# Will this change to a Trainium2 kernel pass its check?

The kernel runs 3 model parts in a row (amd135, samvit, qwen05) on the 8 cores of one Trainium2 chip. It is written with Tile and Bass and kept as a source tree under src/, which a build step joins into one file. The check builds it, runs it in the instruction-level simulator with the race detector on, and compares the outputs with a reference. The source before the change passes.

## The change

~~~diff
--- a/src/amd135/feed.py
+++ b/src/amd135/feed.py
@@ -13,14 +13,18 @@
         k.nc.tensor.wait_ge(s.summed, i + 1)
         norm.flip_blocks(k, sb.xn, i, FLIP[i])
     norm.keep_warm(k, 3, 6)
+    def wide(n, i):
+        name, signal = (("gate", s.gate_done), ("up", s.up_done))[i]
+        c = slice(512 * n, 512 * n + 512)
+        mlp.expand(k, n, lambda b: w[f"{name}{b // 2}"][:, b % 2, c], EXPAND[n % 2][i], signal, n == 0 and i == 0)
     def both(n):
-        for i, (name, signal) in enumerate((("gate", s.gate_done), ("up", s.up_done))):
-            c = slice(512 * n, 512 * n + 512)
-            mlp.expand(k, n, lambda b: w[f"{name}{b // 2}"][:, b % 2, c], EXPAND[n % 2][i], signal, n == 0 and i == 0)
+        wide(n, 0)
+        wide(n, 1)
     def down(n):
         mlp.contract(k, n, w[f"down{n}"], n == PIECES - 1)
-    both(0)
-    both(1)
+    for i in range(2):
+        wide(0, i)
+        wide(1, i)
     mlp.flip_hid(k, 0)
     both(2)
     down(0)
--- a/src/schedule.py
+++ b/src/schedule.py
@@ -87,25 +87,26 @@
         prologue(k, now(a0, "k"), now(a0, "q v"))
         k.odd = nc.sync.partition_id() % 2
         stream.small(k, "masks", s.masks, consts.half_masks(k))
-        stream.start(k, "stream", now(a0, "o"))
+        stream.start(k, "stream", now(a0, "o gate0"))
         transformer(
             k, (lambda: amd_heads.run(k, 0, a0), lambda: amd_attend.run(k, 0), lambda: amd_feed.run(k, 0, a0, False)),
-            ([], behind(s.scored, 1, now(a0, "gate0 gate1 gate2 up0 up1")),
-             behind(s.joined, 2, now(a0, "up2 down0 down1 down2 down3")), now(a1, "k q v o gate0 gate1 gate2")),
+            ([], behind(s.scored, 1, now(a0, "gate1 gate2 up0 up1")),
+             behind(s.joined, 2, now(a0, "up2 down0 down1 down2 down3")), now(a1, "k q v o gate0")),
             after=lambda: later_tables(k),
         )
         transformer(
             k, (lambda: amd_heads.run(k, 1, a1), lambda: amd_attend.run(k, 1), lambda: amd_feed.run(k, 1, a1, True)),
-            ([], behind(s.scored, 13, now(a1, "up0 up1 up2 down0")),
-             behind(s.joined, 4, now(a1, "down1 down2 down3")), now(w, "k q v o up0 up1 up2")),
+            ([], behind(s.scored, 13, now(a1, "gate1 gate2 up0 up1")),
+             behind(s.joined, 4, now(a1, "up2 down0 down1 down2 down3")), now(w, "k q v")),
             waiting=lambda: later_columns(k),
         )
         stream.small(k, "cache", s.cached, qwen_loads.cache_keys(k))
+        stream.start(k, "stream", now(w, "o up0"))
         transformer(
-            k, (lambda: sam_heads.run(k, w), lambda: sam_attend.run(k), None), ([], behind(s.scored, 25, now(w, "up3 up4 up5 down0"))),
-            shared=[k.sb.gather], waiting=lambda: qwen_cache.run(k), beside=lambda cc: exchange.gather_rows(k, cc, exchange.SLOTS, k.sb.xb[:]), between=lambda: store(k, outs[0]),
+            k, (lambda: sam_heads.run(k, w), lambda: sam_attend.run(k), None), ([], behind(s.scored, 25, now(w, "up1 up2 up3"))),
+            shared=[k.sb.gather], waiting=lambda: qwen_cache.run(k), beside=lambda cc: exchange.gather_rows(k, cc, exchange.SLOTS, k.sb.xb[:]),
         )
-        decode(k, w, behind(s.joined, 6, now(w, "down1 down2 down3 down4 down5")))
+        decode(k, w, behind(s.joined, 6, now(w, "down0 up4 down1 up5 down2 down3 down4 down5")))
 def decode(k, sam, loads):
     nc, q = k.nc, open_plan(k)
     w = qwen_loads.pieces(k)
@@ -113,6 +114,7 @@
         for t in (q.q_blocks, q.tile_max):
             nc.gpsimd.memset(t[:], 0.0)
         stream.start(k, "stream", loads)
+        store(k, k.outs[0])
         sam_feed.run(k, sam)
         stream.start(k, "stream", [(w[n], None, 0) for n in ("qkv", "past_v")])
         for n in ("gate", "up"):
~~~

## Review

The change moves weight loads between stream starts and moves store in src/schedule.py and rewrites both() in src/amd135/feed.py. How does transformer order the loads and the store in src/schedule.py?

~~~text
$ cat -n src/schedule.py | sed -n '1,80p'
1	from types import SimpleNamespace
2	from concourse import mybir
3	from src.common import attention, consts, exchange, stream
4	from src.common.arena import open_arena
5	from src.common.signals import open_signals
6	from src.amd135 import attend as amd_attend
7	from src.amd135 import config as amd_config
8	from src.amd135 import feed as amd_feed
9	from src.amd135 import heads as amd_heads
10	from src.amd135 import loads as amd_loads
11	from src.samvit import attend as sam_attend
12	from src.samvit import config as sam_config
13	from src.samvit import feed as sam_feed
14	from src.samvit import heads as sam_heads
15	from src.samvit import loads as sam_loads
16	from src.qwen05 import attend as qwen_attend
17	from src.qwen05 import cache as qwen_cache
18	from src.qwen05 import feed as qwen_feed
19	from src.qwen05 import last as qwen_last
20	from src.qwen05 import loads as qwen_loads
21	from src.qwen05 import project as qwen_project
22	from src.qwen05.plan import open_plan
23	IN_ORDER = {mybir.EngineType.PE, mybir.EngineType.DVE, mybir.EngineType.SP, mybir.EngineType.Pool}
24	def gains_late(ins):
25	    sam = [(ins[f"samvit_{n}"][:], at) for n, at in (("g_a", sam_config.GAIN_A), ("b_a", sam_config.BIAS_A), ("g_m", sam_config.GAIN_M), ("b_m", sam_config.BIAS_M))]
26	    return [(src, at - 24) for src, at in sam + qwen_loads.vectors(ins)]
27	def prologue(k, first, rest):
28	    nc, sb, ins = k.nc, k.sb, k.ins
29	    nc.sync.dma_start(out=sb.xb[:], in_=ins["amd135_x"][:, :])
30	    consts.load_tables(k)
31	    for _, out, src in consts.gain_rows(sb.gains_raw, [(ins["amd135_g_a"][:, :], 0), (ins["amd135_g_m"][:, :], 12)]):
32	        nc.sync.dma_start(out=out, in_=src)
33	    stream.start(k, "stream", first)
34	    nc.sync.dma_start(out=sb.cos[:, 0, :], in_=ins["amd135_cos"][:, :])
35	    nc.sync.dma_start(out=sb.sin[:, 1, :], in_=ins["amd135_sin"][:, :])
36	    stream.start(k, "stream", rest)
37	    attention.prepare(k)
38	    nc.vector.memset(sb.ones_f[:], 1.0)
39	    nc.vector.memset(sb.gains_late[:], 0.0)
40	    nc.vector.tensor_copy(sb.x[:], sb.xb[:])
41	    consts.gains_to_columns(k, sb.gains_raw, 24, 0, 5)
42	    nc.scalar.copy(sb.cos[:, 1, :], sb.cos[:, 0, :])
43	    nc.scalar.mul(sb.sin[:, 0, :], sb.sin[:, 1, :], -1.0)
44	def later_tables(k):
45	    sb = k.sb
46	    late = consts.gain_rows(sb.gains_late, gains_late(k.ins)) + qwen_loads.turn_rows(k, sb.gains_late)
47	    stream.small(k, "late", k.s.late, late + sam_loads.bias_rows(k) + sam_loads.position_biases(k))
48	def later_columns(k):
49	    consts.gains_to_columns(k, k.sb.gains_late, 50, 24, 5)
50	    qwen_loads.turn_matrix(k)
51	    sam_loads.scale_positions(k)
52	def store(k, out):
53	    k.nc.sync.dma_start(out=out[:, :].rearrange("(r p) f -> p r f", r=8), in_=k.sb.gather[:])
54	def transformer(k, stages, loads, shared=(), beside=None, waiting=None, after=None, between=None):
55	    heads, attend, feed = stages
56	    with exchange.open_attention(k, shared) as cc:
57	        stream.start(k, "stream", loads[0])
58	        heads()
59	        exchange.send_heads(k, cc)
60	        if beside:
61	            beside(cc)
62	        if waiting:
63	            waiting()
64	        stream.start(k, "stream", loads[1])
65	        if after:
66	            after()
67	        attend()
68	        exchange.send_full_mix(k, cc)
69	        exchange.send_half_mix(k, cc)
70	    if between:
71	        between()
72	    if feed:
73	        stream.start(k, "stream", loads[2])
74	        feed()
75	        stream.start(k, "stream", loads[3])
76	def run(tc, ins, outs):
77	    nc = tc.nc
78	    arena = open_arena(nc)
79	    k = SimpleNamespace(tc=tc, nc=nc, ins=ins, outs=outs, arena=arena, sb=arena.sb, banks=arena.banks, whole=arena.whole, s=open_signals(tc))
80	    a0, a1, w = amd_loads.pieces(k, 0), amd_loads.pieces(k, 1), sam_loads.pieces(k)
~~~

transformer starts loads[0] before heads, loads[1] before attend, loads[2] before feed, loads[3] after feed; between ran after the exchange context closed. The rest of run and decode was not in those lines. What do behind and now build, and what does decode do before and after the moved store?

~~~text
$ cat -n src/schedule.py | sed -n '80,150p'
80	    a0, a1, w = amd_loads.pieces(k, 0), amd_loads.pieces(k, 1), sam_loads.pieces(k)
81	    s = k.s
82	    def now(w, names):
83	        return [(w[n], None, 0) for n in names.split()]
84	    def behind(signal, count, loads):
85	        return [(loads[0][0], signal, count)] + loads[1:]
86	    with tc.manual_schedule(engines=IN_ORDER):
87	        prologue(k, now(a0, "k"), now(a0, "q v"))
88	        k.odd = nc.sync.partition_id() % 2
89	        stream.small(k, "masks", s.masks, consts.half_masks(k))
90	        stream.start(k, "stream", now(a0, "o"))
91	        transformer(
92	            k, (lambda: amd_heads.run(k, 0, a0), lambda: amd_attend.run(k, 0), lambda: amd_feed.run(k, 0, a0, False)),
93	            ([], behind(s.scored, 1, now(a0, "gate0 gate1 gate2 up0 up1")),
94	             behind(s.joined, 2, now(a0, "up2 down0 down1 down2 down3")), now(a1, "k q v o gate0 gate1 gate2")),
95	            after=lambda: later_tables(k),
96	        )
97	        transformer(
98	            k, (lambda: amd_heads.run(k, 1, a1), lambda: amd_attend.run(k, 1), lambda: amd_feed.run(k, 1, a1, True)),
99	            ([], behind(s.scored, 13, now(a1, "up0 up1 up2 down0")),
100	             behind(s.joined, 4, now(a1, "down1 down2 down3")), now(w, "k q v o up0 up1 up2")),
101	            waiting=lambda: later_columns(k),
102	        )
103	        stream.small(k, "cache", s.cached, qwen_loads.cache_keys(k))
104	        transformer(
105	            k, (lambda: sam_heads.run(k, w), lambda: sam_attend.run(k), None), ([], behind(s.scored, 25, now(w, "up3 up4 up5 down0"))),
106	            shared=[k.sb.gather], waiting=lambda: qwen_cache.run(k), beside=lambda cc: exchange.gather_rows(k, cc, exchange.SLOTS, k.sb.xb[:]), between=lambda: store(k, outs[0]),
107	        )
108	        decode(k, w, behind(s.joined, 6, now(w, "down1 down2 down3 down4 down5")))
109	def decode(k, sam, loads):
110	    nc, q = k.nc, open_plan(k)
111	    w = qwen_loads.pieces(k)
112	    with exchange.open_exchange(k, [q.rows_in, q.messages, q.parts, k.sb.gather], 4) as cc:
113	        for t in (q.q_blocks, q.tile_max):
114	            nc.gpsimd.memset(t[:], 0.0)
115	        stream.start(k, "stream", loads)
116	        sam_feed.run(k, sam)
117	        stream.start(k, "stream", [(w[n], None, 0) for n in ("qkv", "past_v")])
118	        for n in ("gate", "up"):
119	            nc.vector.memset(w[n][:, :, 608:640], 0.0)
120	        stream.start(k, "stream", [(w[n], None, 0) for n in ("o", "gate", "up", "down")])
121	        exchange.send(cc, 0, q.rows_in[:], k.sb.xb[1:32:2, :], "R (S b) f -> S b R f", q.rows_in[:])
122	        qwen_project.run(k, q, w)
123	        exchange.gather_rows(k, cc, 3, k.sb.xb[:])
124	        qwen_attend.run(k, q, w)
125	        exchange.send(cc, 1, q.messages[:].rearrange("p r a n -> p r (a n)"), q.message[:].rearrange("p a n -> p (a n)"), "R p f -> S p R f", q.messages[:], repeat=True)
126	        qwen_feed.run(k, q, w)
127	        exchange.send(cc, 2, q.parts[:], q.part[:], "R p f -> S p R f", q.parts[:], repeat=True)
128	        stream.pause(k, "pause", k.s.q_dve, 30)
129	        store(k, k.outs[1])
130	        qwen_last.run(k, q)
131	    nc.sync.dma_start(out=k.outs[2][:, :], in_=q.y[:])
~~~

The store of sb.gather now follows the opening of decode's exchange. When does src/common/exchange.py tell other cores that gather may be overwritten?

~~~text
$ cat -n src/common/exchange.py | sed -n '1,80p'
1	from src.common.kinds import CORES
2	GROUP = [list(range(CORES))]
3	SLOTS = 4
4	def open_exchange(k, shared, sems):
5	    return k.tc.collective(replica_groups=GROUP, shared_outs=[t[:] for t in shared], sems=sems)
6	def open_attention(k, more=()):
7	    sb = k.sb
8	    return open_exchange(k, [sb.kq, sb.vals, sb.mixF, sb.mixH, *more], SLOTS + len(more))
9	def send(cc, slot, out, src, pattern, acquire, repeat=False):
10	    how = {"repeat": pattern} if repeat else {"rearrange": pattern}
11	    inc = cc.remote_dma_broadcast_einops(out, src, remote_sem=cc.sems[slot], **how)
12	    cc.wait_inc(cc.sems[slot], inc, acquire=[acquire])
13	def send_heads(k, cc):
14	    sb = k.sb
15	    send(cc, 0, sb.kq[0:64], sb.send_kq[:], "R p S f -> S p R f", sb.kq[:])
16	    send(cc, 1, sb.vals[:], sb.send_v[:], "R p S f -> S p R f", sb.vals[:])
17	def send_full_mix(k, cc):
18	    send(cc, 2, k.sb.mixF[:], k.sb.mix_full[:], "R p S f -> S p R f", k.sb.mixF[:])
19	def send_half_mix(k, cc):
20	    send(cc, 3, k.sb.mixH[:], k.sb.mix_half[:], "R p S f -> S p R f", k.sb.mixH[:])
21	def gather_rows(k, cc, slot, src):
22	    send(cc, slot, k.sb.gather[:], src, "R p f -> S p R f", k.sb.gather[:], repeat=True)
~~~

exchange.py lines 4 and 5 pass gather to tc.collective as shared_outs, and gather_rows broadcasts into sb.gather; no handshake is written in those lines. The store moved inside decode's collective could follow the release of gather to other cores. What do the docs say of shared_outs and of the ready signal?

~~~text
$ grep -rnE 'ready signal|shared_outs|entry barrier' docs/trainium-docs
(library or docs, not printed)
~~~

Line 87 of 02-tile.md, among the printed matches, says that a signal that allows other cores' writes into a tile must list it, for a collective through shared_outs. Which code in lib/concourse issues that signal and builds its list?

~~~text
$ grep -rnE 'barrier_signals|release=\[|outs_release|def _?collective\b|TileCollectiveContext\(' lib/concourse
(library or docs, not printed)
~~~

The grep pointed to lib/concourse/tile.py line 2436, where barrier_signals starts as an empty list, and line 2518, where each signal is appended. Which tensors and points in program order does that signal wait for, and is it emitted when the collective opens?

~~~text
$ cat -n lib/concourse/tile.py | sed -n '2462,2540p'
(library or docs, not printed)
~~~

Lines 2480 to 2492, for a group that is no HBM pair, as here with 8 cores, emit the signal at opening with release of the shared tensors, so a store traced later is not covered by it; what else could order it against a peer's gather write stays open. The other hazard is PSUM banks and counts in src/amd135/feed.py. Which banks and signals does each expand name?

~~~text
$ cat -n src/amd135/feed.py | sed -n '1,60p'
1	from src.common import attention, mlp, norm, outproj
2	from src.common.mlp import DOWN, EXPAND, FLIP
3	from src.amd135.config import EPS, GAIN_M, PIECES, WIDTH
4	def pe(k, w):
5	    s, sb = k.s, k.sb
6	    outproj.flip_full(k)
7	    outproj.join(k, w["o"], (0, 1, 2, 3))
8	    norm.keep_warm(k, 8, 6)
9	    outproj.flip_half(k)
10	    outproj.join(k, w["o"], (4, 5), None)
11	    norm.keep_warm(k, 3, 6)
12	    for i in range(2):
13	        k.nc.tensor.wait_ge(s.summed, i + 1)
14	        norm.flip_blocks(k, sb.xn, i, FLIP[i])
15	    norm.keep_warm(k, 3, 6)
16	    def both(n):
17	        for i, (name, signal) in enumerate((("gate", s.gate_done), ("up", s.up_done))):
18	            c = slice(512 * n, 512 * n + 512)
19	            mlp.expand(k, n, lambda b: w[f"{name}{b // 2}"][:, b % 2, c], EXPAND[n % 2][i], signal, n == 0 and i == 0)
20	    def down(n):
21	        mlp.contract(k, n, w[f"down{n}"], n == PIECES - 1)
22	    both(0)
23	    both(1)
24	    mlp.flip_hid(k, 0)
25	    both(2)
26	    down(0)
27	    mlp.flip_hid(k, 1)
28	    both(3)
29	    mlp.flip_hid(k, 2)
30	    down(1)
31	    down(2)
32	    mlp.flip_hid(k, 3)
33	    down(3)
34	def act(k, st):
35	    nc, s, sb = k.nc, k.s, k.sb
36	    outproj.mix_operand(k, nc.scalar.copy, nc.scalar.wait_ge, 0)
37	    outproj.mix_operand(k, nc.scalar.copy, nc.scalar.wait_ge, 1)
38	    nc.scalar.wait_ge(s.widened, 2)
39	    norm.square(k, sb.x[:], sb.hid[:].rearrange("p a f -> p (a f)")[:, 0:768], st)
40	    nc.scalar.wait_ge(s.scaled, 1)
41	    for n in range(PIECES):
42	        mlp.bend_gate(k, n, st[:, 3:4])
43	        if n:
44	            mlp.hid_out(k, n - 1)
45	    mlp.hid_out(k, PIECES - 1)
46	def dve(k, st, gain, last):
47	    nc, s, sb = k.nc, k.s, k.sb
48	    outproj.add_residual(k, sb.xn, (0, 1), s.joined, 1, s.summed)
49	    for i in range(2):
50	        norm.gain_blocks(k, sb.hT2, gain, i, FLIP[i])
51	    outproj.add_residual(k, sb.x, (0, 1), s.joined, 1, s.widened)
52	    nc.vector.wait_ge(s.scaled, 1)
53	    for n in range(PIECES):
54	        mlp.gate_times_up(k, n, st[:, 4:5])
55	    outproj.add_residual(k, sb.xb, DOWN, s.down_done, 2 * PIECES - 1, s.next_in)
56	    if not last:
57	        outproj.add_residual(k, sb.x, DOWN, s.down_done, 2 * PIECES - 1, s.next_x)
58	def run(k, layer, w, last):
59	    s, sb, bank = k.s, k.sb, k.whole
60	    st, gain = sb.stats_m, sb.gains[:, GAIN_M[layer] : GAIN_M[layer] + 6]
~~~

The source of src/amd135/feed.py imports mlp and uses EXPAND, gate_done and up_done. How do expand, bend_gate, gate_times_up and flip_hid count in src/common/mlp.py?

~~~text
$ cat -n src/common/mlp.py | sed -n '1,70p'
1	from src.common.kinds import ACT, BF, OP
2	EXPAND, FLIP, DOWN = ((2, 3), (0, 1)), (4, 5), (6, 7)
3	def expand(k, n, rhs, bank, signal, first_waits, row=None):
4	    nc, sb, s = k.nc, k.sb, k.s
5	    if n == 1:
6	        nc.tensor.wait_ge(s.widened, 2)
7	    if n >= 2:
8	        nc.tensor.wait_ge(s.hid_done, n - 1)
9	    for b in range(6):
10	        if first_waits and b in (0, 3):
11	            nc.tensor.wait_ge(s.operand, 1 + b // 3)
12	        last = nc.tensor.matmul(k.banks[bank], lhsT=sb.hT2[:, b, :], rhs=rhs(b), start=b == 0, stop=b == 5 and row is None)
13	    if row is not None:
14	        p, c = row
15	        last = nc.tensor.matmul(k.banks[bank], lhsT=sb.ones[p : p + 1, :], rhs=sb.rows[p : p + 1, c : c + 512], start=False, stop=True)
16	    last.then_inc(signal, 1)
17	def flip_hid(k, n):
18	    nc, sb, s = k.nc, k.sb, k.s
19	    nc.tensor.wait_ge(s.hid_done, n + 1)
20	    if n >= 2:
21	        nc.tensor.wait_ge(s.hid_ready, n - 1)
22	    ps = k.banks[FLIP[n % 2]][:, 0:256].bitcast(BF)
23	    for b in range(4):
24	        last = nc.tensor.transpose(ps[:, b * 128 : b * 128 + 128], sb.hid[:, n % 2, b * 128 : b * 128 + 128], sb.ident)
25	    last.then_inc(s.hid_flipped, 1)
26	def contract(k, n, w, last_piece, row=None):
27	    nc, sb, s = k.nc, k.sb, k.s
28	    nc.tensor.wait_ge(s.hid_ready, n + 1)
29	    for i, bank in enumerate(DOWN):
30	        c = slice(i * 384, i * 384 + 384)
31	        for b in range(4):
32	            last = nc.tensor.matmul(
33	                k.banks[bank][:, 0:384], lhsT=sb.hidT[:, n % 3, b, :], rhs=w[:, b, c],
34	                start=n == 0 and b == 0, stop=last_piece and b == 3 and row is None,
35	            )
36	        if last_piece and row is not None:
37	            p, at = row
38	            last = nc.tensor.matmul(k.banks[bank][:, 0:384], lhsT=sb.ones[p : p + 1, :], rhs=sb.rows[p : p + 1, at + c.start : at + c.stop], start=False, stop=True)
39	        last.then_inc(s.down_done, 1)
40	def bend_gate(k, n, half_scale):
41	    nc, sb, s = k.nc, k.sb, k.s
42	    nc.scalar.wait_ge(s.gate_done, n + 1)
43	    if n >= 2:
44	        nc.scalar.wait_ge(s.hid_done, n - 1)
45	    nc.scalar.activation(sb.gated[:, n % 2, :], k.banks[EXPAND[n % 2][0]], ACT.Tanh, scale=half_scale).then_inc(s.bent, 1)
46	def hid_out(k, n):
47	    nc, sb, s = k.nc, k.sb, k.s
48	    nc.scalar.wait_ge(s.hid_flipped, n + 1)
49	    ps = k.banks[FLIP[n % 2]][:, 0:256].bitcast(BF)
50	    nc.scalar.copy(sb.hidT[:, n % 3].rearrange("p b t -> p (b t)"), ps).then_inc(s.hid_ready, 1)
51	def gate_times_up(k, n, half_square):
52	    nc, sb, s = k.nc, k.sb, k.s
53	    g, u = (k.banks[b] for b in EXPAND[n % 2])
54	    t = sb.gated[:, n % 2, :]
55	    nc.vector.wait_ge(s.bent, n + 1)
56	    nc.vector.scalar_tensor_tensor(t, t, 1.0, g, OP.add, OP.mult).then_inc(s.bent_twice, 1)
57	    nc.vector.wait_ge(s.bent_twice, n + 1)
58	    nc.vector.wait_ge(s.up_done, n + 1)
59	    if n >= 2:
60	        nc.vector.wait_ge(s.hid_flipped, n - 1)
61	    nc.vector.scalar_tensor_tensor(sb.hid[:, n % 2, :], t, half_square, u, OP.mult, OP.mult).then_inc(s.hid_done, 1)
~~~

EXPAND gives banks 2 and 3 for even n and 0 and 1 for odd n, so the four expands of n 0 and 1 take four distinct banks. mlp.py lines 5 to 8 and 41 to 58 close the expand order: wait widened 2 guards banks 0 and 1, and PE raises gate_done and up_done in order. For gather: which Pool instructions stand in src/, so that a peer's gather send could wait behind rows_in?

~~~text
$ grep -rnE 'gpsimd|wait_inc|block_collective|add_manual_dep|issue_after|Pool' src
src/qwen05/project.py:35:    nc.gpsimd.wait_ge(s.q_act, 2)
src/qwen05/project.py:36:    nc.gpsimd.tensor_tensor(st[:, 2:3], st[:, 0:1], st[:, 1:2], OP.add).then_inc(s.q_pool, 1)
src/qwen05/project.py:37:    nc.gpsimd.wait_ge(s.q_pool, 1)
src/qwen05/project.py:38:    nc.gpsimd.tensor_scalar(st[:, 3:4], st[:, 2:3], 1.0 / WIDTH, EPS, OP.mult, OP.add).then_inc(s.q_pool, 1)
src/qwen05/project.py:39:    nc.gpsimd.wait_ge(s.q_pool, 2)
src/qwen05/project.py:40:    nc.gpsimd.tensor_tensor(st[:, 4:5], st[:, 3:4], sb.minus_half[0:OWN], OP.pow).then_inc(s.q_pool, 1)
src/qwen05/project.py:41:    nc.gpsimd.wait_ge(s.q_pool, 3)
src/qwen05/project.py:42:    nc.gpsimd.tensor_scalar(q.scale_diag[:], sb.ident[0:OWN, 0:OWN], st[:, 4:5], None, OP.mult).then_inc(s.q_pool, 1)
src/qwen05/attend.py:44:    nc.gpsimd.wait_ge(s.q_dve, 17)
src/qwen05/attend.py:45:    nc.gpsimd.tensor_tensor(q.sum[:, 4:6], q.sum[:, 2:4], sb.minus_half[:].to_broadcast([128, 2]), OP.pow).then_inc(s.q_pool, 1)
src/schedule.py:23:IN_ORDER = {mybir.EngineType.PE, mybir.EngineType.DVE, mybir.EngineType.SP, mybir.EngineType.Pool}
src/schedule.py:114:            nc.gpsimd.memset(t[:], 0.0)
src/common/norm.py:9:    nc.gpsimd.wait_ge(s.squared, 1)
src/common/norm.py:10:    nc.gpsimd.tensor_scalar(st[:, 1:2], st[:, 0:1], 1.0 / width, eps, OP.mult, OP.add).then_inc(s.pool_step, 1)
src/common/norm.py:11:    nc.gpsimd.wait_ge(s.pool_step, 1)
src/common/norm.py:12:    last = nc.gpsimd.tensor_tensor(st[:, 2:3], st[:, 1:2], k.sb.minus_half[0:n], OP.pow)
src/common/norm.py:15:        nc.gpsimd.wait_ge(s.pool_step, 2)
src/common/norm.py:16:        nc.gpsimd.tensor_scalar(st[:, 3:4], st[:, 2:3], 0.5, None, OP.mult).then_inc(s.pool_step, 1)
src/common/norm.py:17:        nc.gpsimd.wait_ge(s.pool_step, 3)
src/common/norm.py:18:        last = nc.gpsimd.tensor_tensor(st[:, 4:5], st[:, 3:4], st[:, 2:3], OP.mult)
src/common/norm.py:40:    nc.gpsimd.wait_ge(s.squared, 1)
src/common/norm.py:41:    nc.gpsimd.tensor_scalar(st[:, 14:15], st[:, 13:14], eps, None, OP.add).then_inc(s.pool_step, 1)
src/common/norm.py:42:    nc.gpsimd.wait_ge(s.pool_step, 1)
src/common/norm.py:43:    nc.gpsimd.tensor_tensor(st[:, 15:16], st[:, 14:15], k.sb.minus_half[:], OP.pow).then_inc(s.scaled, 1)
src/common/attention.py:121:    k.nc.gpsimd.wait_ge(k.s.scaled, 1)
src/common/attention.py:122:    k.nc.gpsimd.memset(k.sb.queries[64:65], 0.0).then_inc(k.s.cleared, 1)
src/common/attention.py:140:    nc.gpsimd.memset(sb.kq[64:128], 0.0)
src/common/attention.py:141:    nc.gpsimd.memset(sb.kq[64:65, :, 0:256], 1.0)
src/common/exchange.py:12:    cc.wait_inc(cc.sems[slot], inc, acquire=[acquire])
~~~

project.py line 35 shows a Pool wait on q_act ahead of the second gather send, so a peer's send likely follows the arrival of rows_in; whether a core's own rows_in send waits for its store is open. Where do the docs describe DMA completion semaphores and their sharing?

~~~text
$ grep -rnE '[Cc]ompletion semaphore|DMA-complete|DMASW|DMAHW|sem_round|same semaphore' docs/trainium-docs/programming-models/02-tile.md
(library or docs, not printed)
~~~

The grep pointed to 02-tile.md line 114: by default SP's DMAs draw on eight completion semaphores together with ACT's, and collective sends draw on another four together with signals sent as DMAs, so sharing likely does not tie a send to the store. A tie from the store to a core's rows_in send could come through what writes sb.xb. What do the sections of src/samvit/feed.py wait for and list?

~~~text
$ cat -n src/samvit/feed.py | sed -n '1,80p'
1	from src.common import mlp, norm, outproj
2	from src.common.kinds import ACT, BF
3	from src.common.mlp import DOWN, EXPAND, FLIP
4	from src.samvit.config import BIAS_M, EPS, GAIN_M, PIECES, ROW_UP, ROWS
5	def pe(k, w):
6	    s, sb = k.s, k.sb
7	    outproj.flip_full(k)
8	    outproj.join(k, w["o"], (0, 1, 2, 3))
9	    norm.keep_warm(k, 8, 6)
10	    outproj.flip_half(k)
11	    outproj.join(k, w["o"], (4, 5), ROWS["o"])
12	    norm.keep_warm(k, 12, 6)
13	    for i in range(2):
14	        k.nc.tensor.wait_ge(s.centered, i + 1)
15	        norm.flip_blocks(k, sb.xn, i, FLIP[i])
16	    def up(n):
17	        mlp.expand(k, n, lambda b: w[f"up{n}"][:, b, :], EXPAND[n % 2][0], s.up_done, n == 0, ROW_UP[n])
18	    def down(n):
19	        mlp.contract(k, n, w[f"down{n}"], n == PIECES - 1, ROWS["down"])
20	    up(0)
21	    up(1)
22	    for n in range(3):
23	        mlp.flip_hid(k, n)
24	        up(n + 2)
25	        down(n)
26	    mlp.flip_hid(k, 3)
27	    up(5)
28	    mlp.flip_hid(k, 4)
29	    down(3)
30	    down(4)
31	    mlp.flip_hid(k, 5)
32	    down(5)
33	def act(k):
34	    nc, s, sb = k.nc, k.s, k.sb
35	    outproj.mix_operand(k, nc.scalar.copy, nc.scalar.wait_ge, 0)
36	    outproj.mix_operand(k, nc.scalar.copy, nc.scalar.wait_ge, 1)
37	    for n in range(PIECES):
38	        nc.scalar.wait_ge(s.up_done, n + 1)
39	        if n >= 2:
40	            nc.scalar.wait_ge(s.hid_flipped, n - 1)
41	        nc.scalar.activation(sb.hid[:, n % 2, :], k.banks[EXPAND[n % 2][0]], ACT.Gelu_apprx_tanh).then_inc(s.hid_done, 1)
42	def dve(k, st, gain, bias):
43	    nc, s, sb = k.nc, k.s, k.sb
44	    outproj.add_residual(k, sb.x, (0, 1), s.joined, 1, s.widened)
45	    nc.vector.wait_ge(s.widened, 2)
46	    norm.moments(k, sb.x, st)
47	    norm.center(k, sb.x, sb.xn, st)
48	    for i in range(2):
49	        norm.gain_bias_blocks(k, sb.hT2, gain, bias, i, FLIP[i])
50	    for n in range(PIECES):
51	        nc.vector.wait_ge(s.hid_flipped, n + 1)
52	        ps = k.banks[FLIP[n % 2]][:, 0:256].bitcast(BF)
53	        nc.vector.tensor_copy(sb.hidT[:, n % 3].rearrange("p b t -> p (b t)"), ps).then_inc(s.hid_ready, 1)
54	    outproj.add_residual(k, sb.xb, DOWN, s.down_done, 2 * PIECES - 1, s.next_in)
55	def run(k, w):
56	    s, sb, bank = k.s, k.sb, k.whole
57	    st = sb.stats_m
58	    gain, bias = (sb.gains[:, c : c + 6] for c in (GAIN_M, BIAS_M))
59	    done = {
60	        (s.mix_flipped, 2): [sb.mixF[:], sb.mixH[:]],
61	        (s.mix_ready, 2): [],
62	        (s.joined, 2): [sb.mixT[:], w["o"][:]],
63	        (s.widened, 2): [],
64	        (s.aggregated, 2): [], (s.squared, 1): [], (s.scaled, 1): [sb.minus_half[:]], (s.pool_step, 1): [],
65	        (s.centered, 2): [st[:]],
66	        (s.flipped, 2): [sb.xn[:]],
67	        (s.operand, 2): [sb.gains[:]],
68	        (s.up_done, PIECES): [w[f"up{n}"][:] for n in range(PIECES)] + [sb.hT2[:]],
69	        (s.hid_done, PIECES): [bank[0], bank[2]],
70	        (s.hid_flipped, PIECES): [sb.hid[:], sb.tables[:]],
71	        (s.hid_ready, PIECES): [bank[4], bank[5]],
72	        (s.down_done, 2 * PIECES): [w[f"down{n}"][:] for n in range(PIECES)] + [sb.hidT[:], sb.rows[:], sb.ones[:]],
73	        (s.next_in, 2): [sb.x[:], sb.xb[:], bank[6], bank[7]],
74	    }
75	    with k.tc.tile_critical(name="sam_feed", done=done):
76	        pe(k, w)
77	        act(k)
78	        norm.deviation_scale(k, st, EPS)
79	        dve(k, st, gain, bias)
~~~

The other end of a possible chain lies in src/qwen05/project.py. What do its instructions read ahead of the Pool wait at line 35?

~~~text
$ cat -n src/qwen05/project.py | sed -n '1,80p'
1	from src.common.kinds import ACT, BF, OP
2	from src.qwen05.config import BIAS, BLOCKS, EPS, GAIN_A, OWN, QKV_BLOCKS, WIDTH
3	def columns(k, at, n):
4	    return k.sb.gains[:, at : at + n].unsqueeze(2).to_broadcast([128, n, OWN])
5	def pe(k, q, w):
6	    nc, sb, s, bank = k.nc, k.sb, k.s, k.banks
7	    flip = bank[0][:, 0:6].bitcast(BF)
8	    for b in range(6):
9	        last = nc.tensor.transpose(flip[:, 2 * b : 2 * b + 2], q.rows_in[:, 0, 128 * b : 128 * b + 128], sb.ident[0:OWN, 0:OWN])
10	    last.then_inc(s.q_pe, 1)
11	    nc.tensor.wait_ge(s.q_dve, 2)
12	    for f in range(QKV_BLOCKS):
13	        for b in range(BLOCKS):
14	            last = nc.tensor.matmul(bank[1][:, 2 * f : 2 * f + 2], lhsT=w["qkv"][:, b, 128 * f : 128 * f + 128], rhs=q.hT[:, b, :], start=b == 0, stop=b == BLOCKS - 1)
15	    last.then_inc(s.q_pe, 1)
16	    nc.tensor.wait_ge(s.q_pool, 4)
17	    nc.tensor.matmul(bank[2][:, 0:2], lhsT=sb.ones_f[0:OWN, :], rhs=q.scale_diag[:], start=True, stop=True).then_inc(s.q_pe, 1)
18	    nc.tensor.wait_ge(s.q_dve, 5)
19	    nc.tensor.matmul(bank[3][:, 0:16], lhsT=sb.turn[:], rhs=q.qkvT[:, 0:8, :], start=True, stop=True).then_inc(s.q_pe, 1)
20	def act(k, q):
21	    nc, s, bank = k.nc, k.s, k.banks
22	    flat = q.rows_in[:, 0, :]
23	    nc.scalar.activation(q.squares[:], flat, ACT.Square, accum_out=q.scale[:, 0:1]).then_inc(s.q_act, 1)
24	    nc.scalar.wait_ge(s.q_act, 1)
25	    nc.scalar.activation(q.squares[:, 0:128], flat[:, 0:128], ACT.Square, accum_out=q.scale[:, 1:2]).then_inc(s.q_act, 1)
26	    nc.scalar.wait_ge(s.q_dve, 2)
27	    flip = bank[0][:, 0:6].bitcast(BF).rearrange("p (b t) -> p b t", t=2)
28	    nc.scalar.copy(q.xT[:, 0:6, :], flip)
29	    nc.scalar.copy(q.xT[:, 6, :], flip[:, 0, :]).then_inc(s.q_act, 1)
30	    nc.scalar.wait_ge(s.q_dve, 8)
31	    new = bank[3][:, 14:16].unsqueeze(2).to_broadcast([128, OWN, 128])
32	    nc.scalar.copy(q.new_k[:], new).then_inc(s.q_act, 1)
33	def pool(k, q):
34	    nc, sb, s, st = k.nc, k.sb, k.s, q.scale
35	    nc.gpsimd.wait_ge(s.q_act, 2)
36	    nc.gpsimd.tensor_tensor(st[:, 2:3], st[:, 0:1], st[:, 1:2], OP.add).then_inc(s.q_pool, 1)
37	    nc.gpsimd.wait_ge(s.q_pool, 1)
38	    nc.gpsimd.tensor_scalar(st[:, 3:4], st[:, 2:3], 1.0 / WIDTH, EPS, OP.mult, OP.add).then_inc(s.q_pool, 1)
39	    nc.gpsimd.wait_ge(s.q_pool, 2)
40	    nc.gpsimd.tensor_tensor(st[:, 4:5], st[:, 3:4], sb.minus_half[0:OWN], OP.pow).then_inc(s.q_pool, 1)
41	    nc.gpsimd.wait_ge(s.q_pool, 3)
42	    nc.gpsimd.tensor_scalar(q.scale_diag[:], sb.ident[0:OWN, 0:OWN], st[:, 4:5], None, OP.mult).then_inc(s.q_pool, 1)
43	def dve(k, q):
44	    v, g, s, bank = k.nc.vector, k.sb.gains, k.s, k.banks
45	    flip = bank[0][:, 0:6].bitcast(BF).rearrange("p (b t) -> p b t", t=2)
46	    v.wait_ge(s.q_pe, 1)
47	    v.tensor_tensor(q.hT[:, 0:6, :], flip, columns(k, GAIN_A, 6), OP.mult).then_inc(s.q_dve, 1)
48	    v.tensor_scalar(q.hT[:, 6, :], flip[:, 0, :], g[:, GAIN_A + 6 : GAIN_A + 7], None, OP.mult).then_inc(s.q_dve, 1)
49	    v.wait_ge(s.q_pe, 3)
50	    v.tensor_copy(q.scale_all[:], bank[2][:, 0:2]).then_inc(s.q_dve, 1)
51	    v.wait_ge(s.q_dve, 3)
52	    raw = bank[1][:, 0:18].rearrange("p (f t) -> p f t", t=2)
53	    v.tensor_tensor(q.scaled[:], raw, q.scale_all[:].unsqueeze(1).to_broadcast([128, QKV_BLOCKS, OWN]), OP.mult).then_inc(s.q_dve, 1)
54	    v.wait_ge(s.q_dve, 4)
55	    v.tensor_tensor(q.qkvT[:], q.scaled[:], columns(k, BIAS, QKV_BLOCKS), OP.add).then_inc(s.q_dve, 1)
56	    v.wait_ge(s.q_pe, 4)
57	    turned = bank[3][:, 0:16].rearrange("p (b t) -> p t b", t=2)
58	    lo, hi = slice(0, 64), slice(64, 128)
59	    v.tensor_copy(q.q_blocks[lo, :, 0:7:2], turned[lo, :, 0:4])
60	    v.tensor_copy(q.q_blocks[lo, :, 1:7:2], turned[hi, :, 0:3]).then_inc(s.q_dve, 1)
61	    v.tensor_copy(q.q_blocks[hi, :, 7:14:2], turned[hi, :, 3:7]).then_inc(s.q_dve, 1)
62	    v.tensor_copy(q.q_blocks[hi, :, 8:14:2], turned[lo, :, 4:7]).then_inc(s.q_dve, 1)
63	def run(k, q, w):
64	    sb, s, bank = k.sb, k.s, k.whole
65	    done = {
66	        (s.q_pe, 4): [w["qkv"][:], sb.ones_f[:], sb.tables[:], sb.turn[:]],
67	        (s.q_act, 4): [q.rows_in[:], q.squares[:], q.xT[:], q.new_k[:], bank[0], bank[2]],
68	        (s.q_pool, 4): [sb.minus_half[:], q.scale[:]],
69	        (s.q_dve, 8): [t[:] for t in (q.hT, q.scale_all, q.scaled, q.qkvT, q.q_blocks, q.scale_diag, sb.gains)] + [bank[0], bank[2]],
70	    }
71	    with k.tc.tile_critical(name="project", done=done):
72	        pe(k, q, w)
73	        act(k, q)
74	        pool(k, q)
75	        dve(k, q)
~~~

samvit/feed.py line 54 passes xb and next_in to outproj.add_residual, line 73 lists xb under next_in in done, and project.py lines 23 to 35 put a Pool wait behind rows_in; those lines read no gather, so nothing in them ties the store to the rows_in send. Does the run report a race on gather?

## Verdict

1. The change regroups expands and weight loads, and moves store(outs[0]), a DMA read of sb.gather, from before decode's open_exchange into its body (schedule.py lines 106, 112, 115).
2. Expand order: EXPAND gives four banks for n 0 and 1 (mlp.py line 2). Banks 0 and 1 wait for widened 2 (line 6); PE raises each counter in order of n. The expand order is closed.
3. SP order: the store stands behind joined 6, which PE raises in sam_feed from w["o"], loaded ahead of it. No cycle was seen.
4. Gather: before, the store was traced ahead of the collective, whose ready signal releases shared_outs, gather among them (lib/concourse/tile.py lines 2482 to 2487). Now the signal is traced first, so its release does not cover the read. A peer's second gather_rows likely follows that core's rows_in through the Pool wait (project.py line 35), but the rows_in send depends on xb (samvit/feed.py line 73), and nothing read makes it wait for the store; by default sends and SP DMAs use separate completion semaphores (02-tile.md line 114).
5. The peer's write and the store's read are unordered: a data race. The detector's own rule was not read and stays open.

Forecast: data race.

## The check

~~~text
tile_stack_amd135_samvit_qwen05.py: 31 modules, 1502 lines
E   concourse.bass_interp.WorkerRaceCondition: Worker process crashed during simulation: 1 (exit code 1), 2 (exit code 1), 3 (exit code 1), 4 (exit code 1), 5 (exit code 1), 6 (exit code 1), 7 (exit code 1), 8 (exit code 1)
E   Worker 1 raised bass_rust.RaceCondition: Multi-core race on timed_kernel/gather_135: prior op issued by core 0, current op issued by core 3 (detected on core 0)
E   WRITE(timed_kernel/gather_135) without proper synchronization with prior op READ(timed_kernel/gather_135) that updates DMAHW6_88 to 16, but this WRITE only waited on DMAHW6_88 >= 0. The prior op is SDMA packets on HWDGE queue of SP (qSPDynamicHW) engines 0,1,2,3,4,5,6,7,8,9,10,11,12,13,14,15 (#93 on engine 0).
E   Prior Instruction I-2473 :  SP DMACopy wait:S[DMAHOSTGEN0_88]>=80 out=[dt.bfloat16@out_0_set:[[768, 128], [98304, 8], [1, 768]]] in=[dt.bfloat16@timed_kernel/gather_135_set:[[6144, 128], [768, 8], [1, 768]]] queue=qSPDynamicHW mode=Copy oob_is_err=True cce_op=AluOpType.bypass single_packet=False ant_dge_precooked=True  update:S[DMAHW6_88]+=16 layer=timed_kernel
E   Current Instruction I-2885 :  PL RemoteDMABroadcastHostgenTriggerAnt wait:S[DMAHW6_88]>=16 out=[dt.bfloat16@timed_kernel/gather_135_set:[[6144, 128], [1, 6144]]] in=[dt.bfloat16@timed_kernel/xb_95_set:[[768, 128], [1, 768]]] contiguous_bytes=1536 remote_sem=165 remote_sem_name=collective_0_88 local_sem_update=SyncUpdate(sync_type='semaphore', id=185, ant_name='DMAHOSTGEN2_88', update_mode='sem-add-imm', update_value=16, update_reg=None) src_stride_d=0 src_stride_i=262144 src_stride_j=0 dst_stride_s=1536 dst_stride_i=262144 dst_stride_j=0 dim_i=128 dim_j=1 dst_shared=False cce=0 cce_dtype=0 replica_group_size=8 port_peer_only=False  layer=timed_kernel
E   Prior READ AP: PhysicalAccessPattern(ap=[[6144, 128], [768, 8], [1, 768]], offset=0, dtype=dt.bfloat16, dynamic_ap_info=None, memref='timed_kernel/gather_135', memsetref='timed_kernel/gather_135_set', shape_register=None, bass_ap=None)
E   Current WRITE AP: PhysicalAccessPattern(ap=[[6144, 128], [1, 768]], offset=2304, dtype=dt.bfloat16, dynamic_ap_info=None, memref='timed_kernel/gather_135', memsetref='timed_kernel/gather_135_set', shape_register=None, bass_ap=None)
E   Shadow view of prior READ:954
E   Shadow view of current WRITE:856
E   Prior Instruction Traceback:
E     File "test_sim_stack_amd135_samvit_qwen05.py", line 1161, in test_tile_stack_amd135_samvit_qwen05
E       _rtest()
E     File "test_sim_stack_amd135_samvit_qwen05.py", line 867, in test_tile_stack_amd135_samvit_qwen05
E       _ret = tile_stack_amd135_samvit_qwen05_kernel(tc, ins, outs)
E     File "src/main.py:16, in tile_stack_amd135_samvit_qwen05_kernel
E       schedule__run(tc, ins, outs)
E     File "src/schedule.py:109, in schedule__run
E       schedule__decode(k, w, behind(s.joined, 6, now(w, "down0 up4 down1 up5 down2 down3 down4 down5")))
E     File "src/schedule.py:117, in schedule__decode
E       schedule__store(k, k.outs[0])
E     File "src/schedule.py:53, in schedule__store
E       k.nc.sync.dma_start(out=out[:, :].rearrange("(r p) f -> p r f", r=8), in_=k.sb.gather[:])
E   Current Instruction Traceback:
E     File "test_sim_stack_amd135_samvit_qwen05.py", line 1161, in test_tile_stack_amd135_samvit_qwen05
E       _rtest()
E     File "test_sim_stack_amd135_samvit_qwen05.py", line 867, in test_tile_stack_amd135_samvit_qwen05
E       _ret = tile_stack_amd135_samvit_qwen05_kernel(tc, ins, outs)
E     File "src/main.py:16, in tile_stack_amd135_samvit_qwen05_kernel
E       schedule__run(tc, ins, outs)
E     File "src/schedule.py:109, in schedule__run
E       schedule__decode(k, w, behind(s.joined, 6, now(w, "down0 up4 down1 up5 down2 down3 down4 down5")))
E     File "src/schedule.py:125, in schedule__decode
E       common_exchange__gather_rows(k, cc, 3, k.sb.xb[:])
E     File "src/common/exchange.py:22, in common_exchange__gather_rows
E       common_exchange__send(cc, slot, k.sb.gather[:], src, "R p f -> S p R f", k.sb.gather[:], repeat=True)
E     File "src/common/exchange.py:11, in common_exchange__send
E       inc = cc.remote_dma_broadcast_einops(out, src, remote_sem=cc.sems[slot], **how)
E     File "concourse/tile.py", line 989, in remote_dma_broadcast_einops
E     File "concourse/bass.py", line 830, in remote_dma_broadcast_einops
E   (The other workers' errors are in this exception's `raised`, and on stderr.)
1 failed
~~~

## Finding the cause

The run reported the race on gather: a send from core 3 wrote it on core 0 without being ordered behind core 0's SP store that reads it, and the send's wait on DMAHW6_88 was likely on core 3's own count. The patch opens decode's collective behind sam_feed. Does the ready signal then cover the store, with every engine still able to proceed?

The message names a Multi-core race on gather_135, detected on core 0: the prior read I-2473 is the SP store of schedule.py line 117, the current write I-2885 is core 3's send from gather_rows, line 125. The collective opened in decode lists gather in its shared tensors, and its ready signal releases them when it opens. The change put store(k, k.outs[0]) behind that opening, so the signal that tells the peers that gather is free was traced ahead of the store. I-2885 waits for DMAHW6_88 to reach 16, which likely orders core 3's send behind core 3's own store; the message shows that core 0's store count is not covered, with only 0 waited for. The moved store line of the change set it off.

~~~diff
--- a/src/schedule.py
+++ b/src/schedule.py
@@ -110,12 +110,12 @@
 def decode(k, sam, loads):
     nc, q = k.nc, open_plan(k)
     w = qwen_loads.pieces(k)
+    stream.start(k, "stream", loads)
+    store(k, k.outs[0])
+    sam_feed.run(k, sam)
     with exchange.open_exchange(k, [q.rows_in, q.messages, q.parts, k.sb.gather], 4) as cc:
         for t in (q.q_blocks, q.tile_max):
             nc.gpsimd.memset(t[:], 0.0)
-        stream.start(k, "stream", loads)
-        store(k, k.outs[0])
-        sam_feed.run(k, sam)
         stream.start(k, "stream", [(w[n], None, 0) for n in ("qkv", "past_v")])
         for n in ("gate", "up"):
             nc.vector.memset(w[n][:, :, 608:640], 0.0)
~~~

The check likely passes: the store stays behind the weight loads, is traced before the collective opens, and the ready signal then waits for it. The signal stands behind the Pool steps of sam_feed on the Pool queue, so the wait for joined 6 on SP likely forms no cycle.

~~~text
tile_stack_amd135_samvit_qwen05.py: 31 modules, 1502 lines
Relative error of output 0 in the simulator: 6.249e-03
Relative error of output 1 in the simulator: 7.863e-03
Relative error of output 2 in the simulator: 8.457e-03
1 passed
~~~

The fix was run again with one part left out at a time (lines of the changed kernel):
- src/schedule.py:113: needed; without it: E   AssertionError: relative error 1.000000e+00 > 2e-2 in output 0
- src/schedule.py:116: needed; without it: E   concourse.bass_interp.WorkerRaceCondition: Worker process crashed during simulation: 1 (exit code 1), 2 (exit code 1), 3 (exit code 1), 4 (exit code 1), 5 (exit code 1), 7 (exit code 1), 8 (exit c

## Why

The change moved store(outs[0]), the SP DMA that reads gather, from before decode's exchange.open_exchange in src/schedule.py to inside it. That collective lists gather in its shared tensors; for this group of 8, lib/concourse/tile.py traces the ready signal that releases them at the opening, so the store was traced after it. The run raised RaceCondition on gather_135, detected on core 0: core 3's write from gather_rows against core 0's store, whose DMAHW6_88 count that write had not waited for. The version that passed also moved the weight loads and sam_feed ahead of the opening, so the runs do not isolate the store's place. In these runs the kernel raced with the outs[0] store traced inside decode's collective and passed with it traced before the opening.

Read before the verdict: src/schedule.py:1-80, src/schedule.py:80-150, src/common/exchange.py:1-80, lib/concourse/tile.py:2462-2540, src/amd135/feed.py:1-60, src/common/mlp.py:1-70, src/samvit/feed.py:1-80, src/qwen05/project.py:1-80.
